# Will this change to a Trainium2 kernel pass its check?

The kernel runs 3 model parts in a row (tinyllama, hgrn, minicpm2) on the 8 cores of one Trainium2 chip. It is written with Tile and Bass and kept as a source tree under src/, which a build step joins into one file. The check builds it, runs it in the instruction-level simulator with the race detector on, and compares the outputs with a reference. The source before the change passes.

## The change

~~~diff
--- a/src/common/exchange.py
+++ b/src/common/exchange.py
@@ -64,9 +64,10 @@
         for arm in cx.tc.SwitchCoreId([mybir.EngineType.Pool], n=ARMS):
             rank = arm.logical % 8
             peer = _route(arm, rank, 0)
-            cc.remote_dma(slot(rank), src, remote_sem=arrived, pid=peer.peer_pid, routing_id=peer.peer_routing_id, dma_engine_mask=peer.peer_dma_mask)
+            for to, what in zip(slot(rank), src):
+                cc.remote_dma(to, what, remote_sem=arrived, pid=peer.peer_pid, routing_id=peer.peer_routing_id, dma_engine_mask=peer.peer_dma_mask)
             if rank == 0:
-                engines = sum(bin(_route(arm, r, 0).peer_dma_mask).count("1") for r in range(8))
+                engines = len(src) * sum(bin(_route(arm, r, 0).peer_dma_mask).count("1") for r in range(8))
                 cc.wait_inc(arrived, engines, acquire=[dst])
         self._sent(name)
 def _route(arm, sender, receiver):
--- a/src/common/residual.py
+++ b/src/common/residual.py
@@ -33,7 +33,7 @@
             nc.tensor.transpose(ps[:, m * 128 : (m + 1) * 128], cols[:, m, g * rows : (g + 1) * rows], cx["ident"][:])
         nc.scalar.copy(own[:, g, :], ps[:])
     every = cx[DRAM + name + chunk.name]
-    cx.exchange.send_to_rank0(name + chunk.name, every[:, :, :], lambda r: every[r], own[:].rearrange("p g c -> p (g c)"))
+    cx.exchange.send_to_rank0(name + chunk.name, every[:, :, :], lambda r: [every[r]], [own[:].rearrange("p g c -> p (g c)")])
     out = out[chunk.lo : chunk.lo + chunk.n].rearrange("(g p) (r c) -> g r p c", p=rows, r=owners)
     src = every[:, :, :].rearrange("r p (g c) -> g r p c", g=groups)
     for arm in cx.tc.SwitchCoreId([mybir.EngineType.SP], n=128):
--- a/src/minicpm2/finish.py
+++ b/src/minicpm2/finish.py
@@ -3,7 +3,8 @@
 def run(cx):
     nc, x = cx.nc, cx["x4_all"]
     recv = cx["recv3"]
-    cx.exchange.send_to_rank0("y2", recv[:], lambda r: recv[:, r], cx["part3"][:])
+    groups = [slice(32 * i, 32 * i + SEQS) for i in range(4)]
+    cx.exchange.send_to_rank0("y2", recv[:], lambda r: [recv[rows, r] for rows in groups], [cx["part3"][rows] for rows in groups])
     ps = cx.bank([128, 384], F32, (1,))
     def add(r):
         nc.tensor.matmul(ps[:], lhsT=cx["ident"][:], rhs=recv[:, r, :], start=r == 0, stop=r == 7)
--- a/src/minicpm2/qkv.py
+++ b/src/minicpm2/qkv.py
@@ -27,12 +27,11 @@
     ps = cx.bank([SEQS, 320], F32, (0,))
     for k in range(KT):
         last = nc.tensor.matmul(ps[:], lhsT=h[:, k // 2, k % 2, :], rhs=cx.stream.ktile("wq3", k), start=k == 0, stop=k == KT - 1)
-    yield last
     flat = cx.tile("flat3", [SEQS, 5, 2, 32], F32)
     nc.vector.tensor_scalar(out=flat[:], in0=ps[:].rearrange("t (h s e) -> t h s e", s=2, e=32), scalar1=scale[:], scalar2=None, op0=ALU.mult)
     nc.gpsimd.tensor_copy(cx["new_v"][:SEQS], flat[:, 4].rearrange("t s e -> t (s e)"))
     turned = _rotate(cx, flat)
-    yield
+    yield last
     _place(cx, turned)
 def _rotate(cx, flat):
     nc, a = cx.nc, cx["angles3"]
--- a/src/minicpm2/scores.py
+++ b/src/minicpm2/scores.py
@@ -7,7 +7,6 @@
     for lo, hi in ((0, 512), (512, 641)):
         for j in range(PAIRS):
             nc.tensor.matmul(ps[:, lo:hi], lhsT=qz[:, 72 * j : 72 * j + 72], rhs=kT[:, j, lo:hi], start=j == 0, stop=j == PAIRS - 1)
-    yield
     p = cx.tile("p3", [ROWS, 642], BF16)
     softmax.normalise(cx, p[:, 0:641], softmax.exponents(cx, ps[:, 0:641], p[:, 0:641]))
     yield
--- a/src/schedule.py
+++ b/src/schedule.py
@@ -37,10 +37,13 @@
     consts.warm(cx)
     consts.identity(cx, "ident", BF16)
     consts.identity(cx, "ident32", F32)
+    inputs.load_angles(cx)
     inputs.load(cx)
-    inputs.load_small(cx)
+    cx.stream.feed("wo1")
+    cx.stream.feed("wgu1", count=10)
+    inputs.load_own(cx)
     vectors.load(cx)
-    cx.stream.feed("wo1", "wgu1")
+    cx.stream.feed("wgu1")
     cx.exchange = Exchange(cx, [[(name, EXCHANGES[name]) for name in group] for group in GROUPS])
 def tinyllama(cx):
     qkv1.run(cx)
--- a/src/tinyllama/inputs.py
+++ b/src/tinyllama/inputs.py
@@ -11,12 +11,14 @@
         if t == 1:
             cx.stream.feed("wkv_raw")
     cx.stream.feed("wq")
-def load_small(cx):
+def load_angles(cx):
     nc = cx.nc
     for name in ("tinyllama_cos", "tinyllama_sin"):
         a = cx.tile("angles", [128, TT, 4, 32], BF16)
         nc.scalar.dma_start(out=a[:, :, 0, :], in_=cx.ins[name].rearrange("(t p) e -> p t e", p=128))
         cx.live[name] = a
+def load_own(cx):
+    nc = cx.nc
     t = cx.tile("x_own", [128, TT, 256], BF16)
     src = cx.ins["tinyllama_x"][:, bass.ds(cx.pid * 256, 256)]
     nc.sync.dma_start(out=t[:], in_=src.rearrange("(t p) d -> p t d", p=128))
~~~

## Review

The diff splits send_to_rank0 into a loop of remote_dma calls and multiplies the awaited count by len(src). This read of src/common/exchange.py, the first hunk's file, asks how slot, src, arrived and the semaphores are set, and whether anything else in that file depends on one remote_dma for each sender.

~~~text
$ cat -n src/common/exchange.py | sed -n '1,80p'
1	from concourse import mybir
2	from concourse.replica_groups import get_cc_xor_peer_info
3	from src.common.ctx import F32
4	GROUPS = [list(range(8))]
5	ARMS = 256
6	FROM_ALL = "recv3"
7	DRAM = "dram"
8	SLOTS = 64
9	ROWS = "R p f -> S p R f"
10	class Exchange:
11	    def __init__(self, cx, groups):
12	        self.cx, self.groups, self.at, self.todo, self.unread = cx, groups, -1, [], {}
13	        self._open_next()
14	    def _open_next(self):
15	        self.at += 1
16	        if self.at == len(self.groups):
17	            return
18	        cx, group = self.cx, self.groups[self.at]
19	        self.todo = [name for name, _ in group]
20	        self._settle()
21	        landing = [self._landing(*tile) for _, tiles in group for tile in tiles]
22	        slots = SLOTS if self.at == 0 else 2 * len(landing)
23	        self.opening = cx.tc.collective(replica_groups=GROUPS, shared_outs=landing, sems=slots, stream=f"group{self.at % 2}")
24	        self.cc = self.opening.__enter__()
25	        self.free = list(self.cc.sems)
26	    def _landing(self, buffer, chunk, shape, dtype):
27	        cx = self.cx
28	        if buffer != DRAM:
29	            tile = cx.tile(buffer, shape, dtype, chunk)
30	            if buffer == FROM_ALL:
31	                cx.nc.gpsimd.memset(tile[:], 0.0)
32	            return tile[:]
33	        cx.live[DRAM + chunk] = cx.nc.dram_tensor(f"landing_{chunk}", list(shape), dtype)
34	        return cx[DRAM + chunk][:, :, :]
35	    def _sent(self, name):
36	        assert self.todo.pop(0) == name, name
37	        if not self.todo:
38	            self.opening.__exit__(None, None, None)
39	            self._open_next()
40	    def _settle(self, loose=2):
41	        for key in list(self.unread)[: max(len(self.unread) - loose, 0)]:
42	            cc, slot, count, sources = self.unread.pop(key)
43	            cc.wait_inc(slot, count, acquire_for_writing=sources, block_collective=True)
44	    def finish(self):
45	        self._settle(0)
46	    def send(self, name, parts, form="repeat"):
47	        assert self.todo[0] == name, (self.todo, name)
48	        self._settle(3)
49	        cc, arrived, read = self.cc, self.free.pop(), self.free.pop()
50	        total = 0
51	        for dst, src, pattern in parts:
52	            total += cc.remote_dma_broadcast_einops(dst, src, remote_sem=arrived, local_sem=read, **{form: pattern})
53	        cc.wait_inc(arrived, total, acquire=[dst for dst, _, _ in parts])
54	        count = len(parts) * self.cx.nc.gpsimd.remote_dma_broadcast_local_sem_inc
55	        self.unread[name] = (cc, read, count, [src for _, src, _ in parts])
56	        self._sent(name)
57	    def send_192(self, name, full, half, sent_full, sent_half):
58	        self.send(name, [(full, sent_full, ROWS), (half[0:64, 1:9], sent_half, ROWS), (half[64:128, 0:8], sent_half, ROWS)])
59	    def send_words(self, name, dst, src):
60	        self.send(name, [(dst[:].bitcast(F32), src[:].bitcast(F32), ROWS)])
61	    def send_to_rank0(self, name, dst, slot, src):
62	        assert self.todo[0] == name, (self.todo, name)
63	        cx, cc, arrived = self.cx, self.cc, self.free.pop()
64	        for arm in cx.tc.SwitchCoreId([mybir.EngineType.Pool], n=ARMS):
65	            rank = arm.logical % 8
66	            peer = _route(arm, rank, 0)
67	            cc.remote_dma(slot(rank), src, remote_sem=arrived, pid=peer.peer_pid, routing_id=peer.peer_routing_id, dma_engine_mask=peer.peer_dma_mask)
68	            if rank == 0:
69	                engines = sum(bin(_route(arm, r, 0).peer_dma_mask).count("1") for r in range(8))
70	                cc.wait_inc(arrived, engines, acquire=[dst])
71	        self._sent(name)
72	def _route(arm, sender, receiver):
73	    return get_cc_xor_peer_info(arm.logical - arm.logical % 8 + sender, sender ^ receiver, node_id_4=arm.node_id_4)
~~~

Lines 61-71 answer: send_to_rank0 takes one semaphore, waits on rank 0 for the sum of mask bits and records no unread source; line 31 zeroes recv3 on landing. From the finish.py hunk, this read asks how the matmul and its readers treat rows outside the four slices.

~~~text
$ cat -n src/minicpm2/finish.py | sed -n '1,60p'
1	from src.common.ctx import BF16, F32
2	from src.minicpm2.config import KT, SEQS
3	def run(cx):
4	    nc, x = cx.nc, cx["x4_all"]
5	    recv = cx["recv3"]
6	    cx.exchange.send_to_rank0("y2", recv[:], lambda r: recv[:, r], cx["part3"][:])
7	    ps = cx.bank([128, 384], F32, (1,))
8	    def add(r):
9	        nc.tensor.matmul(ps[:], lhsT=cx["ident"][:], rhs=recv[:, r, :], start=r == 0, stop=r == 7)
10	    add(0)
11	    for k in range(KT):
12	        i, at = k // 3, (k % 3) * 128
13	        lhsT = x[:, k // 2, (k % 2) * 24 : (k % 2) * 24 + 24]
14	        nc.tensor.matmul(ps[32 * i : 32 * i + SEQS, at : at + 128], lhsT=lhsT, rhs=cx["ident"][:], start=False, stop=False)
15	    for r in range(1, 8):
16	        add(r)
17	    y = cx.tile("y2", [128, 384], BF16)
18	    nc.vector.tensor_copy(y[:], ps[:])
19	    for i in range(4):
20	        nc.sync.dma_start(out=cx.outs[2][:, i * 384 : i * 384 + 384], in_=y[32 * i : 32 * i + SEQS, :])
21	    yield
~~~

The finish.py hunk sends the tile part3 into recv3 by row slices of SEQS rows. This grep over src asks where part3, recv3, SEQS, load_small and the send_to_rank0 name are written, read or defined, so that both ends of the new transfer can be opened.

~~~text
$ grep -rnE 'part3|recv3|SEQS =|load_small|send_to_rank0|FROM_ALL|remote_dma' src
src/minicpm2/mlp.py:28:    nc.scalar.mul(cx.tile("part3", [128, 384], BF16)[:], ps[:], DEPTH)
src/minicpm2/plan.py:15:    ("part3", 768, "up3", "fin3"), ("y2", 768, "fin3", "fin3"), ("recv3", 6144, "tail", "fin3"),
src/minicpm2/plan.py:39:    "y2": [("recv3", "", [128, 8, 384], BF16)],
src/minicpm2/finish.py:5:    recv = cx["recv3"]
src/minicpm2/finish.py:6:    cx.exchange.send_to_rank0("y2", recv[:], lambda r: recv[:, r], cx["part3"][:])
src/schedule.py:41:    inputs.load_small(cx)
src/common/exchange.py:6:FROM_ALL = "recv3"
src/common/exchange.py:30:            if buffer == FROM_ALL:
src/common/exchange.py:52:            total += cc.remote_dma_broadcast_einops(dst, src, remote_sem=arrived, local_sem=read, **{form: pattern})
src/common/exchange.py:54:        count = len(parts) * self.cx.nc.gpsimd.remote_dma_broadcast_local_sem_inc
src/common/exchange.py:61:    def send_to_rank0(self, name, dst, slot, src):
src/common/exchange.py:67:            cc.remote_dma(slot(rank), src, remote_sem=arrived, pid=peer.peer_pid, routing_id=peer.peer_routing_id, dma_engine_mask=peer.peer_dma_mask)
src/common/residual.py:36:    cx.exchange.send_to_rank0(name + chunk.name, every[:, :, :], lambda r: every[r], own[:].rearrange("p g c -> p (g c)"))
src/tinyllama/inputs.py:14:def load_small(cx):
~~~

The grep showed one writer of part3 by name, src/minicpm2/mlp.py line 28, and load_small called at src/schedule.py line 41; SEQS was not shown. From the schedule.py hunk and the yields changed in qkv.py and scores.py, this read asks who drives those yields and what order the loads, feeds and exchange groups follow.

~~~text
$ cat -n src/schedule.py | sed -n '1,80p'
1	from concourse import bass, mybir
2	from src.common import arena, consts, matmul, vectors
3	from src.common.chunks import A, B, BODY, TAIL
4	from src.common.ctx import BF16, F32, Ctx
5	from src.common.exchange import Exchange
6	from src.common.stream import Stream
7	from src.common.weave import run as go, some
8	from src.tinyllama import plan as p1, inputs, qkv as qkv1, attention, project as project1, mlp as mlp1, finish as finish1
9	from src.hgrn import plan as p2, gates, scan, project as project2, mlp as mlp2, finish as finish2
10	from src.minicpm2 import plan as p3, cache, qkv as qkv3, scores, mix, project as project3, mlp as mlp3, finish as finish3
11	LOADS = p1.LOADS + p2.LOADS + p3.LOADS
12	BUFFERS = consts.BUFFERS + p1.BUFFERS + p2.BUFFERS + p3.BUFFERS + [b for load in LOADS for b in load.buffers()]
13	EXCHANGES = p1.EXCHANGES | p2.EXCHANGES | p3.EXCHANGES
14	GROUPS = (
15	    ("mixA", "mixB", "xg1A", "xg1B", "xg1 sums A", "xg1 sums B"),
16	    ("part1A", "y0gA", "y0g sums A"),
17	    ("zA", "part1B", "xg2A", "xg2 sums A", "y0gB", "y0g sums B"),
18	    ("zB", "xg2B", "xg2 sums B", "part2A", "part2T", "x3"),
19	    ("y0A", "y0B", "part2D", "m", "x4", "y1A", "y1B", "y2"),
20	)
21	ORDERED = {getattr(mybir.EngineType, e) for e in ("PE", "Activation", "DVE", "Pool", "SP")}
22	ANY = tuple(range(7))
23	def run(tc, ins, outs):
24	    places = arena.solve(BUFFERS)
25	    with tc.tile_pool(name="arena", bufs=1) as sbuf, tc.psum_pool(name="banks", bufs=1) as psum:
26	        cx = Ctx(tc, dict(ins), outs, sbuf, psum, places)
27	        owned = bass.ds((cx.pid % 6) * 256, 256)
28	        for name in ("hgrn_w_o", "minicpm2_w_o"):
29	            cx.ins[name + "_own"] = cx.ins[name][:, owned]
30	        cx.stream = Stream(cx, LOADS)
31	        with tc.manual_schedule(engines=ORDERED):
32	            start(cx)
33	            hgrn(cx, tinyllama(cx))
34	            minicpm2(cx)
35	            cx.exchange.finish()
36	def start(cx):
37	    consts.warm(cx)
38	    consts.identity(cx, "ident", BF16)
39	    consts.identity(cx, "ident32", F32)
40	    inputs.load(cx)
41	    inputs.load_small(cx)
42	    vectors.load(cx)
43	    cx.stream.feed("wo1", "wgu1")
44	    cx.exchange = Exchange(cx, [[(name, EXCHANGES[name]) for name in group] for group in GROUPS])
45	def tinyllama(cx):
46	    qkv1.run(cx)
47	    consts.build(cx)
48	    attention.run(cx, {1: lambda: attention.send(cx, A), 2: lambda: attention.send(cx, B)})
49	    vectors.turn(cx)
50	    gates.prepare(cx)
51	    p1.join_ends(cx)
52	    first, second = project1.run(cx, A, 0), project1.run(cx, B, 1)
53	    some(first, 1)
54	    some(second, 1)
55	    go(first, second)
56	    up, scale = mlp1.up_by_rows(cx, A), mlp1.row(cx, A)
57	    cx.stream.hold(some(up, 1))
58	    cx.stream.feed("wd1", "wg2", "wp2", "wgu2", "k_past")
59	    some(up, 6)
60	    some(scale, 1)
61	    some(up, 3)
62	    go(scale)
63	    some(up, 4)
64	    scale, down = mlp1.row(cx, B), mlp1.down(cx, A, ANY)
65	    some(scale, 1)
66	    go(up)
67	    up = mlp1.up(cx, B, early=True)
68	    some(up, 1)
69	    go(scale)
70	    some(up, 2)
71	    go(down)
72	    return up
73	def hgrn(cx, up):
74	    summed = finish1.reduce(cx, A, 6)
75	    some(up, 2)
76	    some(summed, 1)
77	    some(up, 1)
78	    go(summed)
79	    go(up)
80	    cx.stream.feed("wgu2_rest")
~~~

Lines 31-44 answer for the start: one manual schedule, loads and feeds in source order, the Exchange built afterwards; the driving of the minicpm2 yields was not shown, as the lines ended at 80. Following minicpm2(cx) at line 34, this read asks how many steps the qkv3, scores and finish3 generators are given, and what runs between them.

~~~text
$ cat -n src/schedule.py | sed -n '80,150p'
80	    cx.stream.feed("wgu2_rest")
81	    p2.join_ends(cx)
82	    go(gates.run(cx, A, (0, 1, 2, 3, 4)), scan.run(cx, A))
83	    down, projected = mlp1.down(cx, B, ANY), project2.run(cx, A, 6)
84	    go(down)
85	    turning = cache.turn(cx, lambda: cx.spare)
86	    cx.spare = (2, 3)
87	    some(turning, 6)
88	    go(projected)
89	    summed, up, scale = finish1.reduce(cx, B, 6), mlp2.up(cx, A, A, (0, 1, 4, 5), early=True), mlp2.row(cx, A)
90	    some(summed, 1)
91	    some(scale, 1)
92	    some(up, 1)
93	    go(summed, scale)
94	    some(up, 1)
95	    gated = gates.run(cx, B, (0, 1, 2, 3, 4))
96	    cx.stream.hold(some(gated, 1))
97	    cx.stream.feed("wd2", "wq3")
98	    go(gated, scan.run(cx, B))
99	    qkv3.prepare(cx)
100	    down, projected = mlp2.down(cx, A, ANY), project2.run(cx, B, 6)
101	    some(up, 1)
102	    go(up)
103	    some(down, 6)
104	    some(projected, 1)
105	    cx.spare = (2, 3)
106	    some(turning, 4)
107	    go(projected, down, turning)
108	    tail = mlp2.few(cx, TAIL, B, mlp2.row(cx, B), (0, 1))
109	    cx.stream.hold(some(tail, 1))
110	    cx.stream.feed("v_past", "wp3")
111	    go(tail)
112	def minicpm2(cx):
113	    body = (unit for stage in (mlp2.up(cx, BODY, B, (4, 5, 6)), mlp2.down(cx, BODY, (4, 5, 6))) for unit in stage)
114	    go(finish2.reduce(cx, A, A, 6))
115	    some(body, 1)
116	    go(finish2.reduce(cx, TAIL, B, 6))
117	    some(body, 1)
118	    asking = qkv3.run(cx)
119	    cx.stream.hold(some(asking, 1))
120	    cx.stream.feed("wgu3", "wd3")
121	    some(body, 2)
122	    go(asking, finish1.store(cx, A, 6), finish1.store(cx, B, 5))
123	    scored = scores.run(cx)
124	    some(scored, 1)
125	    go(body, scored, mix.run(cx))
126	    go(finish2.reduce(cx, BODY, B, 2), project3.run(cx), finish2.store(cx, A, 2), finish2.store(cx, B, 0))
127	    matmul.keep_warm(cx, 7168, 3)
128	    go(mlp3.up(cx), mlp3.down(cx), finish3.run(cx))
~~~

Lines 118-125 answer: asking gets one step whose value goes to cx.stream.hold before wgu3 and wd3 are fed, and scored gets one step before body resumes. Following hold and feed, this read of src/common/stream.py asks what hold does with the yielded instruction, on which queues feeds run, and what the new count=10 argument means.

~~~text
$ cat -n src/common/stream.py | sed -n '1,80p'
1	from concourse import mybir
2	from src.common.ctx import BF16
3	RING = 4
4	class Load:
5	    def __init__(self, name, first, last, pieces):
6	        self.name, self.first, self.last, self.pieces = name, first, last, pieces
7	    def buffers(self):
8	        out = []
9	        for i, (shape, *_) in enumerate(self.pieces):
10	            size = 2
11	            for n in shape[1:]:
12	                size *= n
13	            out.append((f"{self.name}.{i}", size, self.first, self.last))
14	        return out
15	class Stream:
16	    def __init__(self, cx, loads):
17	        self.cx, self.turn, self.gate = cx, 0, None
18	        self.loads = {load.name: load for load in loads}
19	        self.arrived = {load.name: [] for load in loads}
20	        self.ring = [cx.tc.alloc_semaphore(f"weights{i}") for i in range(RING)]
21	    def feed(self, *names, count=None):
22	        for name in names:
23	            todo = self.loads[name].pieces[len(self.arrived[name]) :]
24	            for shape, fill, *prepare in todo[:count]:
25	                self._start(name, shape, fill, *prepare)
26	    def hold(self, instruction):
27	        self.gate = instruction
28	    def _start(self, name, shape, fill, prepare=None):
29	        cx, semaphore = self.cx, self.ring[self.turn % RING]
30	        self.turn += 1
31	        tile = cx.tile(f"{name}.{len(self.arrived[name])}", shape, BF16)
32	        parts = fill(cx.ins, tile)
33	        if prepare is not None:
34	            prepare(cx.nc, tile)
35	        with cx.tc.tile_critical(name="load", done={(semaphore, 16 * len(parts)): [tile]}):
36	            section = cx.tc.active_crit_inst
37	            for dst, src in parts:
38	                cx.nc.sync.dma_start(out=dst, in_=src).then_inc(semaphore, 16)
39	        if self.gate is not None:
40	            how = mybir.DependencyInfo(mybir.DependencyClass.Sync, mybir.DependencyReason.DATA)
41	            cx.tc.add_manual_dep(section, self.gate.ins.name, how, reason="weights held for an exchange")
42	            self.gate = None
43	        self.arrived[name].append(tile)
44	    def ktile(self, name, k, *more):
45	        for tile in [tile for load in (name, *more) for tile in self.arrived[load]]:
46	            if k < tile.shape[1]:
47	                return tile[:, k, :]
48	            k -= tile.shape[1]
49	        raise IndexError((name, k))
50	def by_ktiles(count, columns, chunk, parts):
51	    def piece(k, n):
52	        def fill(ins, t):
53	            out = []
54	            for at, src in parts(ins):
55	                src = src.rearrange("(kt p) n -> p kt n", p=128)[:, k : k + n]
56	                out.append((t[:, :, at : at + src.shape[2]], src))
57	            return out
58	        return [128, n, columns], fill
59	    return [piece(k, min(chunk, count - k)) for k in range(0, count, chunk)]
~~~

Stream lines 21-43 answer: feeds go to nc.sync over four ring semaphores in a fixed turn, count caps the pieces, and hold adds a dependency of the next load on the yielded instruction. From the qkv.py hunk, this read asks which engines, banks and tiles the flat3 and _rotate work uses, now that it precedes two body steps.

~~~text
$ cat -n src/minicpm2/qkv.py | sed -n '1,75p'
1	from src.common import norm, transpose, vectors
2	from src.common.ctx import ALU, BF16, F32
3	from src.minicpm2.config import D, GROUP, KT, OWNERS, ROWS, SEQS
4	def prepare(cx):
5	    nc = cx.nc
6	    a = cx.tile("angles3", [SEQS, 2, 32], BF16)
7	    for i, name in enumerate(("minicpm2_cos", "minicpm2_sin")):
8	        nc.scalar.dma_start(out=a[:, i, :], in_=cx.ins[name][0].partition_broadcast(SEQS))
9	    nc.gpsimd.memset(cx.tile("qz", [128, 940], BF16)[:], 0.0)
10	    for name, n in (("new_v", 64), ("p_new", ROWS)):
11	        nc.gpsimd.memset(cx.tile(name, [128, n], BF16)[:], 0.0)
12	    own = cx.tile("own3", [ROWS, SEQS], BF16)
13	    nc.gpsimd.memset(own[:], 1.0)
14	    for base, step in ((0, 1), (GROUP - 1, -1)):
15	        nc.gpsimd.affine_select(out=own[:], in_=own[:], compare_op=ALU.is_ge, fill=0.0, base=base, pattern=[[-GROUP * step, SEQS]], channel_multiplier=step)
16	def gained(cx, gathered, gain, name):
17	    h = cx.tile(name, [128, OWNERS, 2, SEQS], BF16)
18	    at = vectors.ROWS[gain]
19	    g = cx["vec"][:, at : at + KT].rearrange("p (c m) -> p c m", m=2).unsqueeze(3).to_broadcast([128, OWNERS, 2, SEQS])
20	    x = gathered[:, :OWNERS, 0:48].rearrange("p c (m t) -> p c m t", m=2)
21	    cx.nc.vector.tensor_tensor(out=h[:], in0=x, in1=g, op=ALU.mult)
22	    sums = norm.total(cx, gathered[0:SEQS, :OWNERS, 48:50].bitcast(F32))
23	    return h, norm.scale_columns(cx, sums[:], D)
24	def run(cx):
25	    nc = cx.nc
26	    h, scale = gained(cx, cx["x3_all"], "minicpm2_g_a", "h3")
27	    ps = cx.bank([SEQS, 320], F32, (0,))
28	    for k in range(KT):
29	        last = nc.tensor.matmul(ps[:], lhsT=h[:, k // 2, k % 2, :], rhs=cx.stream.ktile("wq3", k), start=k == 0, stop=k == KT - 1)
30	    yield last
31	    flat = cx.tile("flat3", [SEQS, 5, 2, 32], F32)
32	    nc.vector.tensor_scalar(out=flat[:], in0=ps[:].rearrange("t (h s e) -> t h s e", s=2, e=32), scalar1=scale[:], scalar2=None, op0=ALU.mult)
33	    nc.gpsimd.tensor_copy(cx["new_v"][:SEQS], flat[:, 4].rearrange("t s e -> t (s e)"))
34	    turned = _rotate(cx, flat)
35	    yield
36	    _place(cx, turned)
37	def _rotate(cx, flat):
38	    nc, a = cx.nc, cx["angles3"]
39	    cos, sin = (a[:, i, :].unsqueeze(1).to_broadcast([SEQS, 8, 32]) for i in range(2))
40	    out = cx.tile("turned3", [SEQS, 4, 2, 32], BF16)
41	    heads = flat[:, 0:4].rearrange("t h s e -> t (h s) e")
42	    straight, crossed = cx.tile("rot3", [SEQS, 4, 2, 32], F32), cx.tile("rot3", [SEQS, 4, 2, 32], F32)
43	    nc.vector.tensor_tensor(out=straight[:].rearrange("t h s e -> t (h s) e"), in0=heads, in1=cos, op=ALU.mult)
44	    nc.vector.tensor_tensor(out=crossed[:].rearrange("t h s e -> t (h s) e"), in0=heads, in1=sin, op=ALU.mult)
45	    nc.vector.tensor_tensor(out=out[:, :, 0], in0=straight[:, :, 0], in1=crossed[:, :, 1], op=ALU.subtract)
46	    nc.vector.tensor_tensor(out=out[:, :, 1], in0=straight[:, :, 1], in1=crossed[:, :, 0], op=ALU.add)
47	    return out
48	def _place(cx, turned):
49	    nc, kT, qz = cx.nc, cx["kT3"], cx["qz"]
50	    ps = cx.bank([64, 4, SEQS], BF16, (1,))
51	    for n in range(4):
52	        transpose.to_bank(cx, ps[:, n, :], [(0, turned[:, n].rearrange("t s e -> t (s e)"))])
53	    for two in range(2):
54	        rows = slice(two * 64, two * 64 + 64)
55	        to = qz[rows, two * 3 : two * 3 + 936].rearrange("p (j r) -> p j r", r=78)[:, :, 0:3]
56	        src = ps[:, 0:3, two::2].rearrange("p g j -> p j g")
57	        nc.vector.tensor_scalar(out=to, in0=src, scalar1=0.125, scalar2=None, op0=ALU.mult)
58	        nc.vector.tensor_copy(kT[rows, :, 640], ps[:, 3, two::2])
~~~

Lines 24-58 answer: the moved step uses the DVE, Pool for new_v, and tiles flat3, rot3 and turned3, while bank 1 stays behind the yield. From those names, this grep asks which stages the buffer plans give them, the minicpm2 weights and p3, so that overlapping places can be judged.

~~~text
$ grep -rnE '"(flat3|rot3|turned3|new_v|p3|own3|h3|angles|x_own|wo1|wgu1|wq|x_all|vec|recv3|part3)"|Load\("|^SEQS|SEQS, |STAGES|def (solve|_?place)|"qkv3", |"tail", |"fin3"' src
src/minicpm2/mix.py:6:    nc, p, new_v = cx.nc, cx["p3"], cx["new_v"]
src/minicpm2/mix.py:11:    nc.vector.tensor_tensor(out=spread[:], in0=cx["own3"][:], in1=p[:, 640:641].to_broadcast([ROWS, SEQS]), op=ALU.mult)
src/minicpm2/mix.py:12:    new = cx.bank([SEQS, ROWS], BF16, (5,))
src/minicpm2/config.py:2:D, SEQS, PAST, HEAD, GROUP = 1536, 24, 640, 64, 3
src/minicpm2/mlp.py:8:    gate, lift = (cx.bank([SEQS, HIDDEN], F32, (n,)) for n in (4, 5))
src/minicpm2/mlp.py:13:    side, hid = cx.tile("side3", [SEQS, HIDDEN], BF16), cx.tile("hid3", [SEQS, HIDDEN], BF16)
src/minicpm2/mlp.py:27:            nc.tensor.matmul(ps[32 * i : 32 * i + SEQS, :], lhsT=hid[:, k, :], rhs=cx.stream.ktile("wd3", k)[:, i * 384 : i * 384 + 384], start=k == 0, stop=k == 3)
src/minicpm2/mlp.py:28:    nc.scalar.mul(cx.tile("part3", [128, 384], BF16)[:], ps[:], DEPTH)
src/minicpm2/project.py:20:    norm.square_sums(cx, sq[:], 1, x4[0:SEQS, 48:50].bitcast(F32), (3,))
src/minicpm2/plan.py:7:    ("h3", KT * 24 * 2, "qkv3", "qkv3"), ("flat3", 1280, "qkv3", "qkv3"), ("angles3", 128, "up2", "qkv3"),
src/minicpm2/plan.py:8:    ("rot3", 1024, "qkv3", "qkv3", 3), ("turned3", 512, "qkv3", "qkv3"), ("new_v", 128, "up2", "mix"),
src/minicpm2/plan.py:9:    ("qz", 1880, "up2", "scores"), ("own3", 48, "up2", "mix"), ("spread3", 48, "mix", "mix"),
src/minicpm2/plan.py:10:    ("p3", 1284, "scores", "mix"), ("pT3", 720, "mix", "mix"), ("p_new", 144, "up2", "mix"),
src/minicpm2/plan.py:11:    ("m4", 768, "mix", "mix"), ("mA", 48, "mix", "fin3"), ("mB", 48, "mix", "fin3"),
src/minicpm2/plan.py:12:    ("m_full", 384, "tail", "proj3"), ("m_half", 448, "tail", "proj3"),
src/minicpm2/plan.py:13:    ("xn3", 192, "proj3", "proj3"), ("sq3", 96, "proj3", "proj3"), ("x4", 100, "proj3", "fin3"), ("x4_all", 832, "tail", "fin3"),
src/minicpm2/plan.py:15:    ("part3", 768, "up3", "fin3"), ("y2", 768, "fin3", "fin3"), ("recv3", 6144, "tail", "fin3"),
src/minicpm2/plan.py:23:    return [piece(b) for b in range(0, SEQS, STEP)]
src/minicpm2/plan.py:29:    Load("k_past", "upA", "proj2B", _past("minicpm2_k_past")),
src/minicpm2/plan.py:30:    Load("wq3", "gatesB", "qkv3", by_ktiles(KT, 320, 4, lambda ins: [(at, ins["minicpm2_w_" + x]) for at, x in ((0, "q"), (192, "k"), (256, "v"))])),
src/minicpm2/plan.py:31:    Load("v_past", "tail", "mix", _past("minicpm2_v_past")),
src/minicpm2/plan.py:32:    Load("wp3", "tail", "proj3", rows_192("minicpm2_w_o_own")),
src/minicpm2/plan.py:33:    Load("wgu3", "qkv3", "up3", by_ktiles(KT, 960, 1, lambda ins: [(0, ins["minicpm2_w_gate"]), (480, ins["minicpm2_w_up"])])),
src/minicpm2/plan.py:34:    Load("wd3", "qkv3", "up3", [([120, 4, 1536], _down)]),
src/minicpm2/plan.py:39:    "y2": [("recv3", "", [128, 8, 384], BF16)],
src/minicpm2/finish.py:5:    recv = cx["recv3"]
src/minicpm2/finish.py:6:    cx.exchange.send_to_rank0("y2", recv[:], lambda r: recv[:, r], cx["part3"][:])
src/minicpm2/finish.py:14:        nc.tensor.matmul(ps[32 * i : 32 * i + SEQS, at : at + 128], lhsT=lhsT, rhs=cx["ident"][:], start=False, stop=False)
src/minicpm2/finish.py:20:        nc.sync.dma_start(out=cx.outs[2][:, i * 384 : i * 384 + 384], in_=y[32 * i : 32 * i + SEQS, :])
src/minicpm2/scores.py:11:    p = cx.tile("p3", [ROWS, 642], BF16)
src/minicpm2/qkv.py:6:    a = cx.tile("angles3", [SEQS, 2, 32], BF16)
src/minicpm2/qkv.py:10:    for name, n in (("new_v", 64), ("p_new", ROWS)):
src/minicpm2/qkv.py:12:    own = cx.tile("own3", [ROWS, SEQS], BF16)
src/minicpm2/qkv.py:19:    g = cx["vec"][:, at : at + KT].rearrange("p (c m) -> p c m", m=2).unsqueeze(3).to_broadcast([128, OWNERS, 2, SEQS])
src/minicpm2/qkv.py:22:    sums = norm.total(cx, gathered[0:SEQS, :OWNERS, 48:50].bitcast(F32))
src/minicpm2/qkv.py:26:    h, scale = gained(cx, cx["x3_all"], "minicpm2_g_a", "h3")
src/minicpm2/qkv.py:27:    ps = cx.bank([SEQS, 320], F32, (0,))
src/minicpm2/qkv.py:31:    flat = cx.tile("flat3", [SEQS, 5, 2, 32], F32)
src/minicpm2/qkv.py:33:    nc.gpsimd.tensor_copy(cx["new_v"][:SEQS], flat[:, 4].rearrange("t s e -> t (s e)"))
src/minicpm2/qkv.py:39:    cos, sin = (a[:, i, :].unsqueeze(1).to_broadcast([SEQS, 8, 32]) for i in range(2))
(78 lines in all)
~~~

Lines 7-34 of src/minicpm2/plan.py show flat3, rot3, turned3, h3, wgu3 and wd3 share stage qkv3, and p3 spans scores to mix; SEQS is 24. The count hazard at exchange.py line 69 is open. This grep asks where the library defines remote_dma, its mask and its semaphore increments.

~~~text
$ grep -rnE 'def remote_dma|dma_engine_mask|def wait_inc|def add_manual_dep|def get_cc_xor_peer_info|peer_dma_mask|MAX_SEM|max_sem' lib/concourse
(library or docs, not printed)
~~~

The grep pointed to library files such as bass.py 811 and bass2jax.py; it did not show remote_dma's increments, so that count stays open. From body at schedule.py line 113, this read of the hgrn plan asks how long the body's tiles live, since flat3 and p3 are now opened before body steps.

~~~text
$ cat -n src/hgrn/plan.py | sed -n '1,60p'
1	from src.common.chunks import A, B, BODY, TAIL
2	from src.common.ctx import BF16, F32
3	from src.common.stream import Load, by_ktiles
4	from src.hgrn.config import KT
5	BUFFERS = [
6	    ("half_bias", 8, "in", "gatesB"), ("bias_o", 512, "in", "proj2B"), ("ones_row", 384, "in", "proj2B"),
7	    ("row3", 768, "gatesA", "gatesB", 2), ("gate_pre", 768, "gatesA", "gatesB", 2), ("gate_tanh", 768, "gatesA", "gatesB", 2),
8	    ("keep", 768, "gatesA", "gatesB", 4), ("leave", 768, "gatesA", "gatesB", 2), ("feed", 768, "gatesA", "gatesB", 4),
9	    ("lift2", 768, "gatesA", "gatesB", 2), ("side2", 384, "gatesA", "gatesB", 4), ("trail", 768, "gatesA", "gatesB", 4),
10	    ("z", 384, "gatesA", "mix", 4), ("z_full", 3072, "upB", "proj2B"), ("z_half", 3456, "upB", "proj2B"),
11	    ("xn2", 1536, "downB", "proj3", 2), ("xg2", 768, "downB", "mix", 2), ("xg2_allA", 6144, "upB", "proj3"), ("xg2_allB", 6144, "gatesB", "proj3"),
12	    ("row4", 768, "mid", "proj3", 2), ("hid2", 1536, "mid", "proj3", 3),
13	    ("part2", 6144, "up2", "up3", 2), ("recv2A", 6144, "gatesB", "proj3"), ("recv2T", 768, "gatesB", "proj3"), ("recv2D", 5376, "tail", "proj3"),
14	    ("y1", 1536, "up2", "fin3"), ("x3", 100, "tail", "up3"), ("x3_all", 832, "gatesB", "qkv3"),
15	]
16	def rows_192(name):
17	    def fill(ins, t):
18	        src = ins[name]
19	        whole = src.rearrange("(c r) n -> r c n", r=192)
20	        pairs = src.rearrange("(j h r) n -> h r j n", h=2, r=192)
21	        return [(t[:, 0:8], whole[0:128]), (t[0:64, 8:12], pairs[0, 128:192]), (t[64:128, 8:12], pairs[1, 128:192])]
22	    return [([128, KT, 256], fill)]
23	_gate_up = by_ktiles(KT, 1024, 1, lambda ins: [(0, ins["hgrn_w_mgate"]), (512, ins["hgrn_w_mup"])])
24	LOADS = [
25	    Load("wg2", "upA", "gatesB", by_ktiles(KT, 640, 2, lambda ins: [(0, ins["hgrn_w_f"]), (256, ins["hgrn_w_u"]), (448, ins["hgrn_w_y"])])),
26	    Load("wp2", "upA", "proj2B", rows_192("hgrn_w_o_own")),
27	    Load("wgu2", "upA", "proj3", _gate_up[:3]),
28	    Load("wgu2_rest", "gatesA", "proj3", _gate_up[3:]),
29	    Load("wd2", "gatesB", "proj3", by_ktiles(4, 1536, 1, lambda ins: [(0, ins["hgrn_w_mdown"])])),
30	]
31	def join_ends(cx):
32	    for t in cx.stream.arrived["wg2"]:
33	        cx.nc.scalar.copy(t[:, :, 192:256], t[:, :, 384:448])
34	def _half(c):
35	    every = [128, 8, 2 * c.n]
36	    return {
37	        "z": [("z_full", c.name, [128, 8, c.n], BF16), ("z_half", c.name, [128, 9, c.n], BF16)],
38	        "xg2": [("xg2_all", c.name, every, BF16)],
39	        "xg2 sums ": [("sums_all", "xg2" + c.name, [8, c.n], F32)],
40	        "y1": [("dram", "y1" + c.name, [8, c.n // c.groups, c.groups * 256], BF16)],
41	    }
42	EXCHANGES = {name + c.name: tiles for c in (A, B) for name, tiles in _half(c).items()}
43	EXCHANGES |= {"part2" + c.name: [("recv2", c.name, [128, 8, 2 * c.n], BF16)] for c in (A, TAIL, BODY)}
44	EXCHANGES["x3"] = [("x3_all", "", [128, 8, 50], BF16)]
~~~

Lines 6-44 answer: body weights, hid2, recv2D and row4 live to proj3, past qkv3 and scores, so neither earlier tile takes their bytes if arena.solve separates overlapping spans (not read). This grep in docs asks what increments each remote_dma makes on remote_sem.

~~~text
$ grep -rnE 'remote_dma\b|remote_sem|dma_engine_mask|acquire=' docs
(library or docs, not printed)
~~~

The docs grep did not give the increments; it pointed to docs/trainium-docs/collectives.md line 319, whose text was cut. This read around line 319 asks what remote_dma adds to remote_sem for each use, and any shape rule.

~~~text
$ cat -n docs/trainium-docs/collectives.md | sed -n '312,372p'
(library or docs, not printed)
~~~

The lines of collectives.md place remote_dma on Pool and SDMA, but show neither its increments on remote_sem nor a shape rule, so that hazard stays open. The verdict weighs it with the unread scores banks and arena.solve.

## Verdict

1. The change splits the y2 send into four transfers of 24 rows, runs qkv3's flat and rotate work and the scores softmax before body steps, and loads x_own after ten wgu1 pieces.
2. Unsent rows: finish.py line 9 reads 128 partitions of recv3, but rows 24-31 of each group no longer arrive. exchange.py lines 30-31 zero the whole landing tile, so the matmul likely meets zeros; finish.py lines 19-20 store only the SEQS rows. Order of memset and arrivals rests on shared_outs at line 23, as before.
3. Count: line 69 becomes four times the mask sum, matching four remote_dma for each sender, on a semaphore popped at line 63. residual.py passes lists of one. Increments for each transfer and any shape rule were not shown: open, likely sound.
4. Hold: schedule.py line 119 still receives the PE matmul, and stream.py lines 39-42 attach it to the next load. It is ordered before wgu3 either way.
5. Places: flat3, rot3, turned3 and wgu3 share stage qkv3; body weights, hid2 and recv2D last to proj3, p3 from scores to mix. With disjoint places for overlapping spans, no early overwrite follows; arena.solve is unread.
6. Start: the stream's turn order is unchanged; scores banks and inputs.load were not opened, and a cycle there is unlikely.
7. The heaviest risk, step 2 with step 3, likely comes out clean.

Forecast: passes.

## The check

~~~text
tile_stack_tinyllama_hgrn_minicpm2.py: 41 modules, 1414 lines
Relative error of output 0 in the simulator: 4.647e-03
Relative error of output 1 in the simulator: 6.338e-03
Relative error of output 2 in the simulator: 6.592e-03
1 passed
~~~

## What the pass rests on

The check passed, so the outcome is answered; it does not show why. The factor len(src) in the count of exchange.py is new with the change and raises the count that rank 0's reads of recv3 wait for. Without it other increments could meet the wait. This grep asks what the library's race detector reports as SemaphoreRace.

~~~text
$ grep -rnE 'SemaphoreRace|RaceCondition' lib/concourse
(library or docs, not printed)
~~~

The grep pointed to race_detector.pyi lines 41-54 and 141, where SemaphoreRace is a kind of RaceCondition; what raises it was not shown. This read of that stub asks under what conditions a wait below the total of increments is reported.

~~~text
$ cat -n lib/concourse/race_detector.pyi | sed -n '36,115p'
(library or docs, not printed)
~~~

The counted wait_inc orders rank 0's reads of recv3 behind the arrivals, by exchange.py lines 69-70 before the change. This grep in lib/concourse/tile.py asks where wait_inc is defined and how its count becomes a wait, so that a count that is too low can be followed to its effect.

~~~text
$ grep -rnE 'def wait_inc|def remote_dma|def collective|SemaphoreRace|never more than|total of the increments|count_of|every increment|increments' lib/concourse/tile.py
(library or docs, not printed)
~~~

The stub did not give the conditions for a SemaphoreRace; it does list a message that tells a core tracking a remote-DMA group of a single delivery. The grep pointed to lib/concourse/tile.py lines 727 and 1108, wait_inc and remote_dma. This read at 727 asks what a wait_inc count below the increments sent leads to.

~~~text
$ cat -n lib/concourse/tile.py | sed -n '727,806p'
(library or docs, not printed)
~~~

By the docstring, what this core reads from or writes to an acquired buffer afterwards waits for the arrivals, and for a slot that is not a kept semaphore, without block_collective, the marker itself executes nothing; what a count that is too low raises was not shown. This patch removes the factor len(src) and asks whether that count orders the reads of recv3, and by which report it should fail.

The factor len(src) in the count of send_to_rank0 makes rank 0's matmuls in finish.py wait for all four row transfers of each of the eight senders. Without it the acquire of recv3 ends after a quarter of the increments on arrived, which any of the 32 transfers could supply, so the identity matmul may read recv3 before rows have landed. The kernel should fail under the race detector, likely as a semaphore race on the y2 slot; residual.py is unaffected, since its lists have one member.

~~~diff
--- a/src/common/exchange.py
+++ b/src/common/exchange.py
@@ -67,7 +67,7 @@
             for to, what in zip(slot(rank), src):
                 cc.remote_dma(to, what, remote_sem=arrived, pid=peer.peer_pid, routing_id=peer.peer_routing_id, dma_engine_mask=peer.peer_dma_mask)
             if rank == 0:
-                engines = len(src) * sum(bin(_route(arm, r, 0).peer_dma_mask).count("1") for r in range(8))
+                engines = sum(bin(_route(arm, r, 0).peer_dma_mask).count("1") for r in range(8))
                 cc.wait_inc(arrived, engines, acquire=[dst])
         self._sent(name)
 def _route(arm, sender, receiver):
~~~

The build should succeed; the simulator then likely stops core 0, worker 1, with a SemaphoreRace on the y2 arrival semaphore, because the lower count can be met by different increments.

~~~text
tile_stack_tinyllama_hgrn_minicpm2.py: 41 modules, 1414 lines
E   concourse.bass_interp.WorkerRaceCondition: Worker process crashed during simulation: 1 (exit code 1)
E   Worker 1 raised bass_rust.SemaphoreRace: PE (I-17182) waits for semaphore $146 collective_41_88 >= 96, which can be met by core 0 (I-4965) (incremented it to 16), core 0 (I-4966) (incremented it to 32), core 0 (I-4967) (incremented it to 48), core 0 (I-4968) (incremented it to 64), core 7 (I-4953) (incremented it to 72), core 7 (I-4954) (incremented it to 80), core 4 (I-4957) (incremented it to 88), core 7 (I-4955) (incremented it to 96) and also by core 1 (I-4973) (incremented it to 304), core 3 (I-4979) (incremented it to 320), core 3 (I-4980) (incremented it to 336), core 3 (I-4981) (incremented it to 352), core 5 (I-4961) (incremented it to 360), core 5 (I-4962) (incremented it to 368), core 5 (I-4963) (incremented it to 376), core 5 (I-4964) (incremented it to 384): on hardware the wait may pass after either.
1 failed
~~~

## Why

In src/common/exchange.py, send_to_rank0 now issues one remote_dma for each entry of src, and its awaited count grows by the same factor, len(src). For y2 that is four, so the wait_inc that acquires recv3 covers all four transfers of each sender. The broken run bears this out: without the factor, PE on worker 1 waited for 96 on semaphore $146, while the increments listed in the message ran to 384, four times 96, and the run ended in a SemaphoreRace. The runs do not isolate the zeroing of recv3, the changed yields or the reordered loads, which stood in both. In these runs, y2's count held where it summed the mask bits of every transfer sent on its slot, and failed where it covered a quarter of them.

Read before the verdict: src/common/exchange.py:1-80, src/minicpm2/finish.py:1-60, src/schedule.py:1-80, src/schedule.py:80-150, src/common/stream.py:1-80, src/minicpm2/qkv.py:1-75, src/hgrn/plan.py:1-60, docs/trainium-docs/collectives.md:312-372.
